# Will this change to a Trainium2 kernel pass its check?

The kernel runs 3 model parts in a row (gemma, jetmoe, whisper) on the 8 cores of one Trainium2 chip. It is written with Tile and Bass and kept as a source tree under src/, which a build step joins into one file. The check builds it, runs it in the instruction-level simulator with the race detector on, and compares the outputs with a reference. The source before the change passes.

## The change

~~~diff
--- a/src/jetmoe/combine.py
+++ b/src/jetmoe/combine.py
@@ -27,11 +27,11 @@
         copy(k.nc, name, k.mine[in_batch(g)[0]][:, cols], k.sums[b][:])
 def hand_on(k, i):
     spread_rows(k.ex, k.x_next, k.mine[i][0 : OWN // TB, :], batch_columns(i))
-def collect(k, i):
+def collect(k, i, b):
     cols, own = batch_columns(i), OWN // TB
-    def pieces(rank):
-        return [(k.y[ts(rank, own), b, cols], k.mine[i][ts(b, own), :]) for b in range(TB)]
-    k.ex_root.root(pieces, [k.y[:]], own=True, wait=False)
+    k.ex_root.root(
+        lambda rank: [(k.y[ts(rank, own), b, cols], k.mine[i][ts(b, own), :])], [k.y[:]], own=True, wait=False
+    )
 def store(k, b):
     for _, rank in k.net.peers.arms([SP]):
         if not rank:
--- a/src/jetmoe/order.py
+++ b/src/jetmoe/order.py
@@ -121,10 +121,9 @@
     with k.tc.If(flag > 0):
         recompute_dense(k)
 def open_root(k):
-    k.ex_root = Exchange(k.net, [k.y[:]], sends=len(BATCHES), lanes=len(BATCHES), stream="root")
-def collect_rows(k):
-    for i in range(len(BATCHES)):
-        collect(k, i)
+    k.ex_root = Exchange(k.net, [k.y[:]], sends=len(BATCHES) * TB, lanes=len(BATCHES), stream="root")
+def collections(k):
+    return [lambda i=i, b=b: collect(k, i, b) for b in range(TB) for i in range(len(BATCHES))]
 def collected(k):
     k.ex_root.root_arrived([k.y[:]])
     return [lambda _, b=b: store(k, b) for b in range(TB)]
--- a/src/schedule.py
+++ b/src/schedule.py
@@ -13,7 +13,6 @@
         jetmoe_to_whisper(j, w)
         whisper.self_attention(w)
         whisper.self_output(w)
-        jetmoe.collect_rows(j)
         whisper.cross_attention(w)
         whisper.cross_mixing(w)
         whisper.cross_output(w, stores=lambda: jetmoe.collected(j))
@@ -53,4 +52,5 @@
     jetmoe.fallback(j)
     whisper.connect(w, jetmoe.handed(j))
     jetmoe.open_root(j)
+    w.drips += jetmoe.collections(j)
 
--- a/src/whisper/order.py
+++ b/src/whisper/order.py
@@ -26,6 +26,10 @@
         super().__init__(program, "whisper", Space(program.arena, "whisper", WHISPER, WHISPER_BANKS))
         self.mark = {}
         self.oT = None
+        self.drips = []
+def drip(k, n=1):
+    for _ in range(min(n, len(k.drips))):
+        k.drips.pop(0)()
 def prepare(k):
     k.remote = remote_tiles(k)
     load_early(k)
@@ -65,6 +69,7 @@
     more_constants(k)
     evacuate_qk(k)
     swap_c(k)
+    drip(k)
     project_qkv(k, 2)
     self_transposes(k)
     run("M0 T21")
@@ -79,6 +84,7 @@
     warm(1, 0)
     self_mix(k, (0, 1))
     gather_mixO(k)
+    drip(k)
     run("T40")
     self_transposes_c(k)
     run("K30")
@@ -89,6 +95,7 @@
     warm(1, 4)
     self_mix(k, (2,))
     gather_mixC(k)
+    drip(k, 2)
 def self_output(k):
     run = k.background.run
     row_tables(k)
@@ -97,6 +104,7 @@
     k.background.settle()
     k.res1 = residual(k, k.xb, 4, 0, "res1")
     o_projection(k, lambda: run("T41 M2"), lambda: run("norms"))
+    drip(k)
     run("K40 T50 T51 K41 K50 K51 M4 v_bias")
     fold_cq(k)
 def value(k, f, load=2):
@@ -109,24 +117,29 @@
     swap_k(k, 0, 4)
     spread_cq(k)
     swap_k(k, 4, 6)
+    drip(k, 2)
     bg.loads += k.stream.one_by_one(late_weights(k))
     run("V00 V01", load=2)
     cross_q(k)
     run("V10 V11", load=2)
     swap_cq(k)
+    drip(k)
     cross_q_tiles(k)
     bg.settle()
     k.kv_banks[:] = KV_BANKS_BESIDE_SCORES
     k.res2 = residual(k, k.x1f, 5, 2, "res2", more=6)
     swap_v(k, 0, 2)
+    drip(k, 2)
     cross_scores(k, 0)
     cross_qc_tile(k)
     cross_softmax(k, 0)
     value(k, 2)
+    drip(k)
     cross_scores(k, 1)
     cross_softmax(k, 1)
     k.nc.scalar.preload_act_table_set("gelu_apprx_tanh_and_others")
     value(k, 3)
+    drip(k)
     value(k, 4, load=0)
     cross_norm(k, 0)
     value(k, 5, load=0)
@@ -148,6 +161,7 @@
     fold_up(k, (0, 1, 2))
     co_projection(k, lambda: warm(2, 3))
     fold_up(k, (3, 4))
+    assert not k.drips
     k.background.loads += stores()
     k.background.load_rest(k.mark["x2s"])
     final_residual(k)
~~~

## Review

The diff splits the root collection into one send per batch and token block, all on the one Exchange ex_root, and drips them through the Whisper order. Which files hold Exchange, root, root_arrived, lanes and the ex_root uses?

~~~text
$ grep -rnE 'ex_root|class Exchange|def root|root_arrived|lanes|Exchange\(' src
src/jetmoe/order.py:76:    k.ex = Exchange(k.net, remote, sends=3 + len(BATCHES) + 2, lanes=len(BATCHES) + 1)
src/jetmoe/order.py:124:    k.ex_root = Exchange(k.net, [k.y[:]], sends=len(BATCHES), lanes=len(BATCHES), stream="root")
src/jetmoe/order.py:129:    k.ex_root.root_arrived([k.y[:]])
src/jetmoe/combine.py:34:    k.ex_root.root(pieces, [k.y[:]], own=True, wait=False)
src/whisper/order.py:43:    k.ex = Exchange(k.net, [tile[:] for tile in k.remote], sends=20, lanes=1, tally=True)
src/gemma/order.py:28:    k.ex = Exchange(k.net, [tile[:] for tile in early], sends=24, lanes=6, stream="early")
src/gemma/order.py:116:    k.ex_hid = Exchange(k.net, [tile[:] for tile in k.hid.values()], sends=12, lanes=5, stream="hid")
src/gemma/order.py:147:    k.ex_out = Exchange(k.net, [tile[:] for tile in (*k.y_all, k.rows["z"], k.zg_all)], sends=9, lanes=9, stream="out")
src/common/exchange.py:14:class Exchange:
src/common/exchange.py:15:    def __init__(self, net, buffers, sends, lanes, stream=None, tally=False):
src/common/exchange.py:17:        self.block = net.block(buffers, sends + lanes, stream)
src/common/exchange.py:19:        slots = list(self.cc.sems)[-(sends + lanes) :]
src/common/exchange.py:20:        self.arrivals, self.lanes, self.tally = slots[:sends], slots[sends:], tally
src/common/exchange.py:27:        lane = self.lanes.pop(0)
src/common/exchange.py:28:        self.lanes.append(lane)
src/common/exchange.py:76:    def root(self, pieces, buffers, lane=True, own=False, wait=True):
src/common/exchange.py:93:    def root_arrived(self, buffers):
~~~

The grep placed Exchange and its root methods in src/common/exchange.py lines 14 to 93, and ex_root in src/jetmoe/order.py and src/jetmoe/combine.py. How are arrivals and lanes consumed, and what does root do with the pieces?

~~~text
$ cat -n src/common/exchange.py | sed -n '1,80p'
1	import concourse.bass as bass
2	from concourse.kernels.custom_comms import collective
3	from src.common.base import ALL, ALU
4	from src.common.peers import Peers
5	RING = 51
6	EVERY_ENGINE = 16
7	class Net:
8	    def __init__(self, tc):
9	        self.tc, self.nc, self.peers, self.opened = tc, tc.nc, Peers(tc), 0
10	    def block(self, buffers, slots, stream):
11	        n = slots if self.opened else RING
12	        self.opened += 1
13	        return self.tc.collective(replica_groups=ALL, shared_outs=list(buffers), sems=n, stream=stream)
14	class Exchange:
15	    def __init__(self, net, buffers, sends, lanes, stream=None, tally=False):
16	        self.tc, self.nc, self.peers = net.tc, net.nc, net.peers
17	        self.block = net.block(buffers, sends + lanes, stream)
18	        self.cc = self.block.__enter__()
19	        slots = list(self.cc.sems)[-(sends + lanes) :]
20	        self.arrivals, self.lanes, self.tally = slots[:sends], slots[sends:], tally
21	        self.unread = []
22	        self.to_root = []
23	        self.at_root = []
24	    def _lane(self, wanted=True):
25	        if not wanted:
26	            return None
27	        lane = self.lanes.pop(0)
28	        self.lanes.append(lane)
29	        while not self.tally and any(u[0] is lane for u in self.unread):
30	            self._settle_oldest()
31	        return lane
32	    def _close(self):
33	        if self.block is not None:
34	            self.block.__exit__(None, None, None)
35	            self.block = None
36	    def _sent(self, lane, count, sources):
37	        self._close()
38	        if lane is not None:
39	            self.unread.append((lane, count, sources))
40	    @property
41	    def last_send(self):
42	        return self.cc.last_trigger
43	    def everyone(self, dst, src, announce=True, lane=True, **pattern):
44	        arrived, lane = self.arrivals.pop(0), self._lane(lane)
45	        how = {} if lane is None else {"local_sem": lane}
46	        inc = self.cc.remote_dma_broadcast_einops(dst, src, remote_sem=arrived, **how, **pattern)
47	        self._sent(lane, self.nc.gpsimd.remote_dma_broadcast_local_sem_inc, [src])
48	        if announce:
49	            self.announce((arrived, inc, [dst]))
50	        return arrived, inc, [dst]
51	    def scatter(self, dst, src, pattern, **how):
52	        return self.everyone(dst, src, rearrange=pattern, **how)
53	    def gather(self, dst, src):
54	        free = " ".join("abcd"[: len(src.shape) - 1])
55	        return self.everyone(dst, src, repeat=f"R p {free} -> S p R {free}")
56	    def announce(self, arrival):
57	        sem, inc, buffers = arrival
58	        self.cc.wait_inc(sem, inc, acquire=buffers)
59	    def _transfer(self, to, mask, pieces, arrived):
60	        pieces = [([src], [bass.Dst(dst, rid=to.rid, pnc=to.pnc, write_sem=arrived.sem)]) for dst, src in pieces]
61	        return bass.RemoteDMATransfer(dma_engine_mask=mask, pieces=pieces, alu_op=bass.HOSTGEN_ALU_COPY)
62	    def pair(self, moves):
63	        arrived, lane = self.arrivals.pop(0), self._lane()
64	        share = EVERY_ENGINE // len(moves(0))
65	        for arm, rank in self.peers.arms():
66	            transfers = []
67	            for n, (flip, pieces) in enumerate(moves(rank % 2)):
68	                to, mask = self.peers.reach(arm, rank ^ flip)
69	                mine = sum(1 << e for e in range(n * share, (n + 1) * share))
70	                assert mask & mine == mine, (arm.logical, mask)
71	                transfers.append(self._transfer(to, mine, pieces, arrived))
72	            self.cc.remote_dma_fused(transfers, local_sem=lane)
73	        every = [piece for parity in range(2) for _, pieces in moves(parity) for piece in pieces]
74	        self._sent(lane, EVERY_ENGINE, [src for _, src in every])
75	        self.announce((arrived, EVERY_ENGINE, [dst for dst, _ in every]))
76	    def root(self, pieces, buffers, lane=True, own=False, wait=True):
77	        arrived, lane = self.arrivals.pop(0), self._lane(lane)
78	        if lane is not None:
79	            self.to_root.append((lane, [src for _, src in pieces(0)]))
80	        for arm, rank in self.peers.arms():
~~~

Each send takes one arrival semaphore and, if a lane is wanted, the first of the lanes in turn, and _lane settles only unread entries, while root keeps its lanes in to_root. What does the rest of root send per rank, and how does root_arrived wait on lanes and arrivals?

~~~text
$ cat -n src/common/exchange.py | sed -n '76,150p'
76	    def root(self, pieces, buffers, lane=True, own=False, wait=True):
77	        arrived, lane = self.arrivals.pop(0), self._lane(lane)
78	        if lane is not None:
79	            self.to_root.append((lane, [src for _, src in pieces(0)]))
80	        for arm, rank in self.peers.arms():
81	            to, mask = self.peers.reach(arm, 0)
82	            if rank or own:
83	                how = {} if lane is None else {"local_sem": lane}
84	                self.cc.remote_dma_fused([self._transfer(to, mask, pieces(rank), arrived)], **how)
85	            if not rank and wait:
86	                self._wait_at_root(arrived, own, mask, buffers)
87	        self._close()
88	        if not wait:
89	            self.at_root.append((arrived, own))
90	    def _wait_at_root(self, arrived, own, mask, buffers):
91	        increments = self.peers.root_increments + own * mask.bit_count()
92	        self.cc.wait_inc(arrived, increments, acquire=list(buffers))
93	    def root_arrived(self, buffers):
94	        for arm, rank in self.peers.arms():
95	            mask = self.peers.reach(arm, 0)[1]
96	            for (read, sources), (_, own) in zip(self.to_root, self.at_root):
97	                if rank or own:
98	                    self.cc.wait_inc(read, mask.bit_count(), acquire_for_writing=sources, block_collective=True)
99	            for arrived, own in () if rank else self.at_root:
100	                self._wait_at_root(arrived, own, mask, buffers)
101	        self.at_root, self.to_root = [], []
102	    def _settle_oldest(self):
103	        lane, count, sources = self.unread.pop(0)
104	        self.cc.wait_inc(lane, count, acquire_for_writing=sources, block_collective=True)
105	    def release(self, tile):
106	        while any(src.tensor.name == tile[:].tensor.name for u in self.unread for src in u[2]):
107	            self._settle_oldest()
108	    def settle(self):
109	        if self.tally and self.unread:
110	            sources = [src for u in self.unread for src in u[2]]
111	            self.unread = [(self.unread[0][0], sum(u[1] for u in self.unread), sources)]
112	        while self.unread:
113	            self._settle_oldest()
114	def sum_over_cores(tc, part, total):
115	    collective(tc, "AllReduce", ALU.add, ALL, ins=[part], outs=[total])
116	def gather_over_cores(tc, part, every):
117	    collective(tc, "AllGather", ALU.bypass, ALL, ins=[part], outs=[every])
~~~

The drips sum to 1 + 1 + 2 + 1 + 2 + 1 + 2 + 1 + 1 = 12, and root_arrived waits once per to_root entry although a lane now carries several sends. Hazards: a shared lane's partial count, an early write into y at the root, mine freed early. What are TB, OWN, BATCHES, and where do y and mine lie?

~~~text
$ grep -rnE '\bTB\b *=|\bOWN\b *=|BATCHES *=|TB, |def batch_columns|"mine|"y"|k\.mine|k\.y\b|\.y =|root_increments|SPACE|"y' src
src/jetmoe/dispatch.py:41:    k.rs_wide = k.tile("late", "rs_wide", [P, 2, TB, P])
src/jetmoe/dispatch.py:43:        nc.vector.tensor_copy(k.rs_wide[:, n], part[:].rearrange("p (b o) -> p b o", o=1).to_broadcast([P, TB, P]))
src/jetmoe/dispatch.py:46:    accumulate(nc, out, [(k.rs_wide[:, n // TB, n % TB, :], k.pick[:, n % TB, :]) for n in range(2 * TB)])
src/jetmoe/owners.py:4:from src.jetmoe.config import CAP, E, OWN, TB, WIN
src/jetmoe/owners.py:20:    k.mine_total = k.tile("early", "mine_total", [P, 1])
src/jetmoe/owners.py:21:    pool.tensor_copy(k.mine_total[:], sums[:, 0:1])
src/jetmoe/config.py:3:TB = T // P
src/jetmoe/config.py:13:OWN = T // N_CORES
src/jetmoe/config.py:29:BATCHES = ((0,), (1,), (2, 3))
src/jetmoe/config.py:44:def batch_columns(i):
src/jetmoe/fallback.py:11:from src.jetmoe.config import batch_columns, CAP, D, E, EPS, N_BANKS, ND, NF, OWN, T, TB, WIN
src/jetmoe/fallback.py:43:        self.mine = tile("hid", "mine", [P, E], F32)
src/jetmoe/fallback.py:97:    with tc.For_i(0, TB, 1) as b:
src/jetmoe/fallback.py:117:    for i, mine in enumerate(k.mine):
src/jetmoe/route.py:15:        select(pool, by_tile(k.pair[:]), ALU.not_equal, 1.0, -half, 1, (-TB, -1))
src/jetmoe/route.py:26:    k.routed_to = k.tile("early", "mask", [P, TB, E], F32)
src/jetmoe/route.py:28:    run = k.earlier = k.tile("early", "run", [P, TB, E], F32)
src/jetmoe/route.py:40:        before=(k.lower[:], k.total[:]), starts=(k.mine_total[:], k.before[:]), counts=(k.groups[:], k.total[:]),
src/jetmoe/route.py:50:    pos = k.tile("early", "pos", [P, TB, E], F32)
src/jetmoe/route.py:52:        pos[:], k.earlier[:], before.rearrange("p (b e) -> p b e", b=1).to_broadcast([P, TB, E]), ALU.add
src/jetmoe/route.py:54:    k.pos1 = k.tile("early", "pos1", [P, TB, E], F32)
src/jetmoe/route.py:59:    prod = k.tile("early", "prod", [P, TB, E], F32)
src/jetmoe/route.py:60:    nc.vector.tensor_tensor(prod[:], k.pos1[:], sel.to_broadcast([P, TB, E]), ALU.mult)
src/jetmoe/route.py:61:    mine = k.tile("early", "mine", [P, TB], F32)
src/jetmoe/route.py:63:    k.pick = k.tile("early", "pick", [P, TB, CAP])
src/jetmoe/order.py:124:    k.ex_root = Exchange(k.net, [k.y[:]], sends=len(BATCHES), lanes=len(BATCHES), stream="root")
src/jetmoe/order.py:129:    k.ex_root.root_arrived([k.y[:]])
src/jetmoe/plan.py:18:    lay("x", y=[P, TB, D])
src/jetmoe/plan.py:20:    k.y_send = [k.tile("ws", f"y_send{i}", [P, 2, batch_width(i)]) for i in batches]
src/jetmoe/plan.py:24:    lay("keep", hs=(2, [P, FSL]), s_send=[P, TB, DSL], wsd=[P, FSJ, DSL])
src/jetmoe/plan.py:26:    lay("early", gates=[P, TB, E])
src/jetmoe/plan.py:30:    k.y_recv = [k.tile("recv", f"y_recv{i}", [P, 2, batch_width(i)]) for i in batches]
src/jetmoe/plan.py:31:    k.mine = [
src/jetmoe/plan.py:32:        k.tile(region, f"mine{i}", [OWN, batch_width(i)], at=at)
src/jetmoe/plan.py:33:        for i, (region, at) in enumerate((("mine0", 0), ("x", MINE1), ("mine2", 0)))
src/jetmoe/routed.py:4:from src.jetmoe.config import BLOCKS_BEFORE, BLOCKS_PER_PIECE, N_BANKS, N_PIECES, ND, NF, PER_BANK, TB, UP_START
src/jetmoe/loads.py:23:    k.stream.aside(nc.scalar, [(k.gates_own[b::TB, :], own[b]) for b in range(TB)])
src/jetmoe/loads.py:27:        k.stream.aside(k.nc.gpsimd, [(k.sx[OWN + b : P : TB, :], k.x[b][own, :]) for b in range(TB)])
src/jetmoe/combine.py:27:        copy(k.nc, name, k.mine[in_batch(g)[0]][:, cols], k.sums[b][:])
src/jetmoe/combine.py:29:    spread_rows(k.ex, k.x_next, k.mine[i][0 : OWN // TB, :], batch_columns(i))
(67 lines in all)
~~~

The kernel passes its lane and arrival counts to wait_inc of the library, which has not been seen yet, nor have collective and remote_dma_fused. In which files and lines of lib are these defined?

~~~text
$ grep -rnE 'def (wait_inc|collective|remote_dma_fused|remote_dma_broadcast_einops|last_trigger|_?trigger.*|acquire_for_writing|__exit__)\b|block_collective|acquire_for_writing' lib/concourse
(library or docs, not printed)
~~~

The grep named lib/concourse/tile.py for the collective and its wait_inc, with wait_inc at line 727. Does wait_inc add up counts over several waits on one slot?

~~~text
$ cat -n lib/concourse/tile.py | sed -n '670,749p'
(library or docs, not printed)
~~~

The body of wait_inc begins after line 749 of lib/concourse/tile.py. What does it say of a wait for part of the sends?

~~~text
$ cat -n lib/concourse/tile.py | sed -n '750,829p'
(library or docs, not printed)
~~~

src/jetmoe/config.py gives BATCHES three entries, but TB and OWN were shown only in terms of T so far. What are the values of T and the columns per batch in src/jetmoe/config.py?

~~~text
$ cat -n src/jetmoe/config.py | sed -n '1,60p'
1	from src.common.base import cut, EIGHT, N_CORES, P
2	T = 512
3	TB = T // P
4	D = 2048
5	NEXT_D = 1280
6	ND = D // P
7	E = 8
8	F = 2816
9	NF = F // P
10	FS = 1408
11	FSL = FS // N_CORES
12	FSA, FSB = P, FSL - P
13	OWN = T // N_CORES
14	EPS = 1e-5
15	CAP = 168
16	WIN = 32
17	STRIDE = 170
18	PER_BANK = 3
19	N_BANKS = 8
20	UNIT = 2048
21	PIECE = 2 * UNIT
22	N_PIECES = ND * F // PIECE
23	BLOCKS_PER_PIECE = PIECE // P
24	RING = 11
25	UP_START = 10
26	BLOCKS_BEFORE = 11
27	GROUPS = ((0, 6), (6, 6), (12, 2), (14, 2))
28	N_GROUPS = len(GROUPS)
29	BATCHES = ((0,), (1,), (2, 3))
30	DOWN = (
31	    [(r, 2, 0, 16) for r in range(0, 10, 2)]
32	    + [(r, 4, 0, 6) for r in range(10, 22, 4)]
33	    + [(10, 3, 6, 10), (13, 3, 6, 10)]
34	    + [(16, 3, 6, 6), (19, 3, 6, 6)]
35	    + [(16, 3, 12, 4), (19, 2, 12, 4), (21, 1, 12, 4)]
36	)
37	SPENT_FROM = len(DOWN) - RING
38	RING_PARTS = (0, 2, 4, RING, 2 * N_PIECES + len(DOWN))
39	BESIDE = dict(dmas=4, flight=6)
40	COMPLETE = (7, 11, 14, 14)
41	SEND_BEHIND = COMPLETE[1]
42	FSJ = FSL // 16
43	DSL = D // N_CORES
44	def batch_columns(i):
45	    first, (last, n) = GROUPS[BATCHES[i][0]][0], GROUPS[BATCHES[i][-1]]
46	    return slice(first * P, (last + n) * P)
47	def batch_width(i):
48	    return batch_columns(i).stop - batch_columns(i).start
49	def in_batch(g):
50	    i = next(i for i, groups in enumerate(BATCHES) if g in groups)
51	    return i, GROUPS[g][0] * P - batch_columns(i).start
52	def input_shard_spec():
53	    return {
54	        **cut("w_gate w_up w_down", EIGHT, None, None),
55	        **cut("w_sg w_su w_sd", None, EIGHT),
56	    }
~~~

TB = 512/128 = 4 and BATCHES has 3, so 12 sends meet 12 drips on 3 lanes of 4 sends each. The regions x, mine0 and mine2 were named in src/jetmoe/plan.py lines 18 to 33. Where does src set the offsets of the regions for Jetmoe and Whisper, so that neighbours of y and mine can be compared?

~~~text
$ grep -rnE 'WHISPER\b|JETMOE\b|mine0|mine2|class Arena|class Space' src
src/jetmoe/order.py:6:from src.common.plan import JETMOE
src/jetmoe/order.py:26:        super().__init__(program, "jetmoe", Space(program.arena, "jetmoe", JETMOE, {}))
src/jetmoe/plan.py:33:        for i, (region, at) in enumerate((("mine0", 0), ("x", MINE1), ("mine2", 0)))
src/whisper/order.py:6:from src.common.plan import KV_BANKS_BESIDE_SCORES, WHISPER, WHISPER_BANKS
src/whisper/order.py:26:        super().__init__(program, "whisper", Space(program.arena, "whisper", WHISPER, WHISPER_BANKS))
src/common/arena.py:12:class Arena:
src/common/arena.py:24:class Space:
src/common/plan.py:17:JETMOE = {
src/common/plan.py:20:    "mine2": (105472, 1024),
src/common/plan.py:21:    "mine0": (159744, 1536),
src/common/plan.py:33:WHISPER = {
src/common/plan.py:67:check_apart([JETMOE[r] for r in ("ws", "early", "late")], [GEMMA[r] for r in ("hid0", "h2", "wo")])
src/common/plan.py:68:check_apart([WHISPER[r] for r in ("first", "memT", "early")], [JETMOE[r] for r in ("recv", "ws", "keep")])
src/common/plan.py:69:check_apart([JETMOE[r] for r in ("mine0", "mine2")], [*DENSE.values(), *(WHISPER[r] for r in WHISPER)])
src/common/plan.py:70:check_apart([WHISPER[r] for r in ("remote", "first", "memT", "early")], DENSE.values())
src/common/plan.py:71:check_apart([JETMOE["x"], JETMOE["next"]], [*DENSE.values(), *(WHISPER[r] for r in WHISPER if r != "x")])
src/common/plan.py:72:assert GEMMA_Y == JETMOE["x"] and JETMOE["next"] == WHISPER["x"]
~~~

Lines 67 to 72 of src/common/plan.py were shown without their tables. What are the offsets and sizes of Jetmoe's x, mine0, mine2 and next, and of Whisper's regions, so that the earlier writes to y can be weighed?

~~~text
$ cat -n src/common/plan.py | sed -n '1,75p'
1	from src.common.arena import check_apart
2	CONST = (210688, 2304)
3	GEMMA = {
4	    "h2": (0, 18432),
5	    "hid0": (18432, 18432),
6	    "hid1": (36864, 18432),
7	    "hid2": (55296, 18432),
8	    "hid3": (73728, 18432),
9	    "wo": (92160, 9216),
10	    "wr": (101376, 9216),
11	    "w0": (110592, 24576),
12	    "w1": (135168, 24576),
13	    "w2": (159744, 24576),
14	    "keep": (184320, 26368),
15	}
16	GEMMA_Y = (162176, 18432)
17	JETMOE = {
18	    "ring": (0, 90112),
19	    "hs_all": (90112, 11264),
20	    "mine2": (105472, 1024),
21	    "mine0": (159744, 1536),
22	    "xT": (110592, 16384),
23	    "recv": (126976, 8192),
24	    "rows": (135168, 8064),
25	    "ws": (143232, 11264),
26	    "early": (154496, 5248),
27	    "x": (162176, 18432),
28	    "late": (180608, 3712),
29	    "keep": (184320, 23808),
30	    "next": (208128, 2560),
31	}
32	DENSE = {"w": (110592, 24576), "hid": (143232, 11264), "x": (188416, 19712)}
33	WHISPER = {
34	    "remote": (0, 32768),
35	    "first": (32768, 57344),
36	    "memT": (90112, 15360),
37	    "late": (106496, 28672),
38	    "early": (135168, 8064),
39	    "wide": (143232, 15744),
40	    "work": (180608, 27520),
41	    "x": (208128, 2560),
42	}
43	GEMMA_BANKS = {
44	    "xT": (0, 1, 6), "rot": 7, "k": 2, "v": 3, "q": (4, 5),
45	    "scores": 6, "turned": 1, "mix": 7,
46	    "gain": (7, 2), "y": (2, 3), "row_y": 1, "row_x": 1, "sum_y": 0, "sum_x": 6, "x1T": 0, "r2": 6,
47	    "w_gate": (4, 2), "w_up": (5, 3),
48	    "w_gate_piped": (0, 2, 4), "w_up_piped": (1, 3, 5),
49	    "y2": (6, 5), "row_z": (0, 0, 0, 1), "sum_z": (7, 7, 7, 0),
50	}
51	DOWN_BANKS = ((0, 3), (3, 3), (6, 3), (9, 3), (12, 2), (14, 2))
52	CUT_BANKS = ({"vector": 0, "scalar": 1}, {"vector": 2, "scalar": 3}, {"vector": 4}, {"scalar": 5})
53	TURN_BANKS = ((6, 7), (6, 7), (0, 1), (4, 5))
54	SUM_BANKS = ({"vector": 2, "scalar": 3}, {"vector": 6, "scalar": 7}, {"vector": 6}, {"scalar": 7})
55	WHISPER_BANKS = {
56	    "b_qkv": 2, "columns": 5,
57	    "x_own": 3, "hT": (7, 5), "qk": 6, "v": 7, "qk_turned": 5, "qkc_turned": 7,
58	    "self_scores": (6, 5, 7), "self_P": 6, "self_mix": 5,
59	    "project": (5, 6), "gram": 7,
60	    "memT": (0, 1),
61	    "cq_rows": 0, "cq_gb": 5, "cq": 7, "cq_turned": 7, "cqc": 5,
62	    "scores": (0, 3), "P": (0, 1, 3, 4), "norm": 0, "mix": 2, "mix_c": 5,
63	    "up_gb": 4, "x2_turned": 7, "up": (0, 1, 2, 3, 4), "ln3": 6, "down": (7, 5, 0), "reduce": 4,
64	}
65	KV_BANKS = [2, 3, 4]
66	KV_BANKS_BESIDE_SCORES = [6, 7]
67	check_apart([JETMOE[r] for r in ("ws", "early", "late")], [GEMMA[r] for r in ("hid0", "h2", "wo")])
68	check_apart([WHISPER[r] for r in ("first", "memT", "early")], [JETMOE[r] for r in ("recv", "ws", "keep")])
69	check_apart([JETMOE[r] for r in ("mine0", "mine2")], [*DENSE.values(), *(WHISPER[r] for r in WHISPER)])
70	check_apart([WHISPER[r] for r in ("remote", "first", "memT", "early")], DENSE.values())
71	check_apart([JETMOE["x"], JETMOE["next"]], [*DENSE.values(), *(WHISPER[r] for r in WHISPER if r != "x")])
72	assert GEMMA_Y == JETMOE["x"] and JETMOE["next"] == WHISPER["x"]
~~~

The plan tables keep x (162176 to 180608), mine0 and mine2 apart from Whisper's regions, by lines 69 and 71 (line 71 leaves out Whisper's own x, which the table puts at 208128). Lane waits go up in four parts: which lines of lib say when a wait below the total of the sends in flight is reported or refused?

~~~text
$ grep -rnE 'SemaphoreRace|below the total|could be met|satisf(y|ied) (by|the wait)|in flight on (one|the same)|out of order' lib/concourse
(library or docs, not printed)
~~~

lib/concourse/kernels/custom_comms/ring_allgather_16_cores_pipelined.py line 388 speaks of a target met by a mix of engines. What do its surrounding lines say of several sends counted on one semaphore?

~~~text
$ cat -n lib/concourse/kernels/custom_comms/ring_allgather_16_cores_pipelined.py | sed -n '368,412p'
(library or docs, not printed)
~~~

The lane hazard has both sides read: 4 sends per lane, and waits for one send's count each. Does the check report that the first lane wait can be met by increments of different sends?

## Verdict

1. The change replaces 3 root sends by TB * len(BATCHES) = 4 * 3 = 12, issued b outer, i inner, on 3 lanes. The drips sum to 1+1+2+1+2+1+2+1+1 = 12, so the assert holds.
2. Memory: src/common/plan.py lines 69 and 71 keep mine0, mine2 and x (y and mine1) apart from Whisper's regions other than Whisper's x; that one (208128) lies behind Jetmoe's x, which ends at 162176+18432 = 180608. Earlier writes into y meet no Whisper tile.
3. Arrivals: exchange.py line 77 gives each send its own semaphore, so arrival counts stay whole.
4. Lanes: before, each lane counted one send. Now lane 0 counts sends 0, 3, 6 and 9, and likewise the others. _lane settles only entries of unread, and root appends to to_root, so _lane puts no wait on a lane between its root sends.
5. root_arrived waits once per send for mask.bit_count() (lines 96 to 98). If wait_inc accumulates, as its text suggests, the first wait asks for a quarter of the lane's total, and engines' increments from different sends can meet it. Only the last wait per lane asks for the total. A library comment describes such a mix on a shared receive semaphore.
6. Open: the detector's own rule, which was not read. Step 5 weighs most: likely a semaphore race.

Forecast: semaphore race.

## The check

~~~text
tile_stack_gemma_jetmoe_whisper.py: 50 modules, 3088 lines
E   concourse.bass_interp.WorkerRaceCondition: Worker process crashed during simulation: 1 (exit code 1), 2 (exit code 1), 3 (exit code 1), 4 (exit code 1), 5 (exit code 1), 6 (exit code 1), 7 (exit code 1), 8 (exit code 1)
E   Worker 1 raised bass_rust.SemaphoreRace: Pool (I-11929) waits for semaphore $133 collective_32_88 >= 48, which can be met by Pool (I-8489) (incremented it to 48) and also by Pool (I-10667) (incremented it to 96): on hardware the wait may pass after either.
E   (The other workers' errors are in this exception's `raised`, and on stderr.)
1 failed
~~~

## Finding the cause

The run raised SemaphoreRace on collective_32_88: the wait for 48 can be met by the increment to 48 and also by the one to 96. Which semaphores, values and instructions do the other workers' errors in check.log name, and do they point to lines of exchange.py?

~~~text
$ grep -rnE 'SemaphoreRace|exchange\.py|combine\.py|RaceCondition|collective_3' check.log
30:bass_rust.SemaphoreRace: Pool (I-11977) waits for semaphore $133 collective_32_88 >= 48, which can be met by Pool (I-8492) (incremented it to 48) and also by Pool (I-10670) (incremented it to 96): on hardware the wait may pass after either.
44:bass_rust.SemaphoreRace: Pool (I-11893) waits for semaphore $133 collective_32_88 >= 40, which can be met by Pool (I-8486) (incremented it to 40) and also by Pool (I-10664) (incremented it to 64): on hardware the wait may pass after either.
58:bass_rust.SemaphoreRace: Pool (I-11881) waits for semaphore $133 collective_32_88 >= 40, which can be met by Pool (I-8485) (incremented it to 40) and also by Pool (I-10663) (incremented it to 64): on hardware the wait may pass after either.
72:bass_rust.SemaphoreRace: Pool (I-11917) waits for semaphore $133 collective_32_88 >= 40, which can be met by Pool (I-8488) (incremented it to 40) and also by Pool (I-10666) (incremented it to 64): on hardware the wait may pass after either.
86:bass_rust.SemaphoreRace: Pool (I-11905) waits for semaphore $133 collective_32_88 >= 40, which can be met by Pool (I-8487) (incremented it to 40) and also by Pool (I-10665) (incremented it to 64): on hardware the wait may pass after either.
100:bass_rust.SemaphoreRace: Pool (I-11965) waits for semaphore $133 collective_32_88 >= 48, which can be met by Pool (I-8491) (incremented it to 48) and also by Pool (I-10669) (incremented it to 96): on hardware the wait may pass after either.
114:bass_rust.SemaphoreRace: Pool (I-11953) waits for semaphore $133 collective_32_88 >= 48, which can be met by Pool (I-8490) (incremented it to 48) and also by Pool (I-10668) (incremented it to 96): on hardware the wait may pass after either.
128:bass_rust.SemaphoreRace: Pool (I-11929) waits for semaphore $133 collective_32_88 >= 48, which can be met by Pool (I-8489) (incremented it to 48) and also by Pool (I-10667) (incremented it to 96): on hardware the wait may pass after either.
142:E   concourse.bass_interp.WorkerRaceCondition: Worker process crashed during simulation: 1 (exit code 1), 2 (exit code 1), 3 (exit code 1), 4 (exit code 1), 5 (exit code 1), 6 (exit code 1), 7 (exit code 1), 8 (exit code 1)
143:E   Worker 1 raised bass_rust.SemaphoreRace: Pool (I-11929) waits for semaphore $133 collective_32_88 >= 48, which can be met by Pool (I-8489) (incremented it to 48) and also by Pool (I-10667) (incremented it to 96): on hardware the wait may pass after either.
~~~

All eight errors name collective_32_88: four wait for 48 with a rival increment to 96, four wait for 40 with a rival to 64; no source line is named. These gaps fit four sends of 16 or of 8 on one lane. Does one wait per lane for all its sends remove the race?

SemaphoreRace on collective_32_88: the wait for 48 can be met by the increment to 48 and by a later one to 96 = 48 + 3 * 16; on the other cores 40 and 64 = 40 + 3 * 8. These are four sends on one lane. order.py now opens ex_root with 12 sends on 3 lanes, and exchange.py line 79 enters each send's lane in to_root, which _lane's settling of unread does not cover. All four sends are issued before root_arrived, whose lines 96 to 98 wait for mask.bit_count() per send. The first wait on a lane therefore asks for one send's count while four are in flight, and increments of another send can supply it. The sends multiplied by TB with unchanged lanes set it off; before, each lane carried one send.

~~~diff
--- a/src/common/exchange.py
+++ b/src/common/exchange.py
@@ -93,9 +93,12 @@
     def root_arrived(self, buffers):
         for arm, rank in self.peers.arms():
             mask = self.peers.reach(arm, 0)[1]
-            for (read, sources), (_, own) in zip(self.to_root, self.at_root):
-                if rank or own:
-                    self.cc.wait_inc(read, mask.bit_count(), acquire_for_writing=sources, block_collective=True)
+            for lane in self.lanes:
+                sends = [s for (read, s), (_, own) in zip(self.to_root, self.at_root) if read is lane and (rank or own)]
+                if sends:
+                    read = [src for sources in sends for src in sources]
+                    count = len(sends) * mask.bit_count()
+                    self.cc.wait_inc(lane, count, acquire_for_writing=read, block_collective=True)
             for arrived, own in () if rank else self.at_root:
                 self._wait_at_root(arrived, own, mask, buffers)
         self.at_root, self.to_root = [], []
~~~

The build likely succeeds and the SemaphoreRace on collective_32_88 should go away, since each lane gets one wait for the total of its four sends. The twelve sends and their drips stay as the change placed them, and the outputs likely match the reference.

~~~text
tile_stack_gemma_jetmoe_whisper.py: 50 modules, 3091 lines
Relative error of output 0 in the simulator: 7.891e-03
Relative error of output 1 in the simulator: 8.938e-03
Relative error of output 2 in the simulator: 1.001e-02
1 passed
~~~

## Why

The change opens ex_root in src/jetmoe/order.py with 12 sends but leaves 3 lanes, so each lane semaphore counts four sends. In src/common/exchange.py, root enters its lanes in to_root, while _lane settles entries of unread, so a lane is reused without a wait on its earlier root sends. After all four, root_arrived waited for mask.bit_count() once per send. The run raised SemaphoreRace on collective_32_88: on worker 1, a wait for 48 could be met by the increment to 48 or by one to 96. The patch altered these waits alone, to one per lane for the total of its sends, and the check passed.

On the lanes of ex_root, waiting for one send's count failed with four sends issued and not yet waited for, and held with one; a single wait for the total of four also held.

Read before the verdict: src/common/exchange.py:1-80, src/common/exchange.py:76-150, lib/concourse/tile.py:670-749, lib/concourse/tile.py:750-829, src/jetmoe/config.py:1-60, src/common/plan.py:1-75, lib/concourse/kernels/custom_comms/ring_allgather_16_cores_pipelined.py:368-412.
